# Will this change to a Trainium2 kernel pass its check?

The kernel runs 3 model parts in a row (pythia410, gru, glmedge) on the 8 cores of one Trainium2 chip. It is written with Tile and Bass and kept as a source tree under src/, which a build step joins into one file. The check builds it, runs it in the instruction-level simulator with the race detector on, and compares the outputs with a reference. The source before the change passes.

## The change

~~~diff
--- a/src/schedule.py
+++ b/src/schedule.py
@@ -126,10 +126,11 @@
     e_loads.out_weights(e, S, w.ei, p.xT_done[4])
     yield 0.0
 ORDER = (
-    "LNPFNPLLLO PPTLFFFFFF FFTFFFFFFF BBBKBBBBKB FBOBFFFBFB BFFBBFFLBB BBBFFFMBBF BOBKTBBBBF FBBCBFFBBF BBBBBBGGGL "
-    "GBFGFCKFLT FFCFGFFFFB RFBGBBFBGB BBBBBGBGBB FFBLRFFBRB BBGGBBBRBF KFBFKLRLCF CRRFFFGCF",
-    "GFGGFGFBRF BFBBRBBBBL BBGBFFBFBB GRBFFFBBBB BRBRRBBFFF FFBFGGFRFF BCRFFRGRFC GEGEBGGBEB BEBRERREEE",
-    "RBBBGEBBLR EGEBEBERRR BBBBBEEBBB BRBEBRBBBB ERCECRR",
+    "PLPLNLFOPP TFFFTFFFFF FNFFFFFFBL BBBBBBBBBF OBFFFFFFBB BBBFBBFBBF FBFBBBBFBB LBFBBKTFBM BCBBBBFBBB FOFGGGBGGF "
+    "FTCKFFCFFF FGFBFRFBBB GBFBBBBGBB GBBBFGBFRB FBBRGBLBLG BBFRBFBFKF CGKRFRLRFC LFFC",
+    "FFBFFRFFGB BGRBBBBGBF GBLBBBBFFG BRBGFFBLFB BLBBBRBRRB FEBLFEGGEE RKFCRFFCEE FRRFGGEEGE FKFFFGFBGB BBRRRBEBRE "
+    "BBGBBRBG",
+    "BERRREBBBE EBBBBRBBBR BBBBBEBERC CERR",
 )
 def parts(w):
     chains = dict(P=prepares(w), N=norm(w.L, w.p, w.k, w.ring, w.X, 1), F=fronts(w), B=backs(w), C=close(w), T=late_sends(w), O=others(w), G=gru_steps(w), R=gru_rows(w),
~~~

## Review

The diff replaces the ORDER strings in src/schedule.py, which seem to decide in which order chains named by letters P, N, F, B, C, T, O, G, R, L, K, M, E advance. This look asks how parts builds those chains and how the letters of ORDER are consumed.

~~~text
$ cat -n src/schedule.py | sed -n '90,165p'
90	        yield from e_prepare.keys(w.L, w.e, w.k, w.ring, q)
91	def glm(w):
92	    L, e, k, ring = w.L, w.e, w.k, w.ring
93	    yield from e_project.rms(L, e, w.v, k, ring, w.pid, w.g.yg_in)
94	    yield from e_project.project(L, e, ring)
95	    yield from e_project.rotate(L, e, k, ring)
96	    yield from e_attend.scores(L, e, k, ring)
97	    yield from e_attend.soft(L, e, k, ring)
98	    yield from e_attend.mix(L, e, ring, w.X)
99	    yield from output(L, e, k, ring, w.X, w.S, w.pid, w.y2d)
100	def later_loads(w):
101	    S, p, g, e = w.S, w.p, w.g, w.e
102	    S.lane.wait(p.xs_in[0])
103	    S.longest = 512
104	    loads.up_weights(p, S, w.pi)
105	    S.lane.wait(p.land_in[0])
106	    yield 0.0
107	    loads.down_weights(p, S, w.pi)
108	    yield 0.0
109	    g_loads.recurrent(g, S, w.gi, w.pid)
110	    yield 0.0
111	    loads.columns(p, S, w.pi, w.pid)
112	    for q in range(2):
113	        e_loads.keys(e, S, w.ei, q)
114	    yield 0.0
115	    g_loads.mlp(g, S, w.gi)
116	    yield 0.0
117	    for q in range(2, 6):
118	        e_loads.keys(e, S, w.ei, q)
119	        yield 0.0
120	    e_loads.kv_weights(e, S, w.ei)
121	    yield 0.0
122	    e_loads.values(e, S, w.ei)
123	    yield 0.0
124	    e_loads.q_weights(e, S, w.ei, p.xT_in[4], p.xT_done[3])
125	    yield 0.0
126	    e_loads.out_weights(e, S, w.ei, p.xT_done[4])
127	    yield 0.0
128	ORDER = (
129	    "LNPFNPLLLO PPTLFFFFFF FFTFFFFFFF BBBKBBBBKB FBOBFFFBFB BFFBBFFLBB BBBFFFMBBF BOBKTBBBBF FBBCBFFBBF BBBBBBGGGL "
130	    "GBFGFCKFLT FFCFGFFFFB RFBGBBFBGB BBBBBGBGBB FFBLRFFBRB BBGGBBBRBF KFBFKLRLCF CRRFFFGCF",
131	    "GFGGFGFBRF BFBBRBBBBL BBGBFFBFBB GRBFFFBBBB BRBRRBBFFF FFBFGGFRFF BCRFFRGRFC GEGEBGGBEB BEBRERREEE",
132	    "RBBBGEBBLR EGEBEBERRR BBBBBEEBBB BRBEBRBBBB ERCECRR",
133	)
134	def parts(w):
135	    chains = dict(P=prepares(w), N=norm(w.L, w.p, w.k, w.ring, w.X, 1), F=fronts(w), B=backs(w), C=close(w), T=late_sends(w), O=others(w), G=gru_steps(w), R=gru_rows(w),
136	                  M=g_prepare.mlp(w.L, w.g, w.v, w.ring), K=glm_keys(w), E=glm(w), L=later_loads(w))
137	    begin(w)
138	    play(chains, ORDER[0])
139	    yield (*w.y0d[0:3], w.y1d[0])
140	    play(chains, ORDER[1])
141	    yield w.y0d[3], *w.y1d[1:3]
142	    play(chains, ORDER[2])
143	    yield w.y0d[4], *w.y1d[3:5], w.y2d
~~~

The chains are built at lines 134 to 143, three strings are played with yields of output tensors between, and L is later_loads, whose waits at lines 124 and 126 rest on order. This look asks what begin and the other chains of src/schedule.py do at each step.

~~~text
$ cat -n src/schedule.py | sed -n '1,80p'
1	from src.common.weave import play, run
2	from src.glmedge import attend as e_attend
3	from src.glmedge import loads as e_loads
4	from src.glmedge import prepare as e_prepare
5	from src.glmedge import project as e_project
6	from src.glmedge.output import output
7	from src.gru import loads as g_loads
8	from src.gru import mlp as g_mlp
9	from src.gru import prepare as g_prepare
10	from src.gru import steps
11	from src.gru.config import GROUPS
12	from src.pythia410 import attend, loads, prepare
13	from src.pythia410.down import down
14	from src.pythia410.ln import norm, send, spread, warm
15	from src.pythia410.qkv import qkv
16	from src.pythia410.total import total
17	from src.pythia410.up import up
18	def begin(w):
19	    L, S, Q, k, p, ring = w.L, w.S, w.Q, w.k, w.p, w.ring
20	    loads.tokens(p, S, w.pi, w.pid, 0)
21	    loads.tokens(p, S, w.pi, w.pid, 1)
22	    loads.qkv_weights(p, S, w.pi)
23	    loads.vectors(p, Q, w.pi)
24	    loads.small(p, Q, w.pi)
25	    warm(L, k, ring)
26	    run(norm(L, p, k, ring, w.X, 0))
27	    send(p, w.X, 0)
28	def prepares(w):
29	    L, k, p, ring = w.L, w.k, w.p, w.ring
30	    prepare.qkv(L, p, k, ring)
31	    yield 0.0
32	    prepare.angles(L, p, k, ring)
33	    yield 0.0
34	    prepare.up(L, p, ring)
35	    yield 0.0
36	    prepare.constants(L, p, k)
37	    yield 0.0
38	def others(w):
39	    L, k, v, g, e = w.L, w.k, w.v, w.g, w.e
40	    e_prepare.tables(L, e)
41	    g_loads.vectors(v, w.S, w.gi, w.pid)
42	    e_loads.vectors(v, w.S, w.ei)
43	    e_loads.angles(e, w.S, w.ei)
44	    yield 0.0
45	    v.turn(L, w.ring.take(L.pe), k.ident, k.ready)
46	    yield from g_prepare.state(L, g, v, k, w.ring)
47	    yield from e_prepare.rotation(L, e, k)
48	def fronts(w):
49	    L, p, k, ring = w.L, w.p, w.k, w.ring
50	    yield from spread(L, p, 0)
51	    for c in range(5):
52	        yield from qkv(L, p, k, ring, c)
53	        if c < 4:
54	            yield from spread(L, p, c + 1)
55	        yield from up(L, p, ring, c)
56	        for t in (2 * c, 2 * c + 1):
57	            yield from attend.peaks(L, p, k, ring, t)
58	def backs(w):
59	    L, p, k, ring = w.L, w.p, w.k, w.ring
60	    for c in range(5):
61	        for f in (attend.shift, attend.weights, attend.mix):
62	            for t in (2 * c, 2 * c + 1):
63	                yield from f(L, p, k, ring, t)
64	        yield from attend.turn_mix(L, p, k, ring, c)
65	        yield from down(L, p, ring, w.X, c)
66	def late_sends(w):
67	    for c in range(1, 5):
68	        send(w.p, w.X, c, w.p.recv_in[c - 3] if c > 2 else w.p.land_in[0])
69	        yield 0.0
70	def close(w):
71	    for c in range(5):
72	        yield from total(w.L, w.p, w.k, w.ring, w.X, w.S, c, w.y0d)
73	def gru_steps(w):
74	    for c in range(4):
75	        yield from steps.drive(w.L, w.g, w.k, w.p.xg, w.p.xg_in, c)
76	        for s in (2 * c, 2 * c + 1):
77	            yield from steps.step(w.L, w.g, w.X, s)
78	def gru_rows(w):
79	    L, g, ring = w.L, w.g, w.ring
80	    for n, (s0, s1) in enumerate(GROUPS):
~~~

Lines 66 to 69 show T sends chunks 1 to 4, and N is norm with argument 1. In the old ORDER both N letters precede the first T; in the new one the second N comes after two T letters. src/pythia410/ln.py, imported at line 14, holds norm and send: what does each N step write, and what does send read?

~~~text
$ cat -n src/pythia410/ln.py | sed -n '1,80p'
1	from src.common.names import ALU, BF16, P
2	from src.common.pe import turn
3	from src.pythia410.config import EPS, KT, D
4	def norm(L, m, k, ring, X, j):
5	    pe, act, dve = L.pe, L.act, L.dve
6	    e, n = dve.eng, (P, 32)[j]
7	    x = m.xin[0:n, j, :]
8	    dve.wait(*m.x_in[j])
9	    e.bn_stats(m.st[0:n, j, 0, :], x[:, 0:512])
10	    a = dve.mark(e.bn_stats(m.st[0:n, j, 1, :], x[:, 512:1024]))
11	    dve.wait(a)
12	    a = dve.mark(e.bn_aggr(m.mv[0:n, j, :], m.st[0:n, j].rearrange("p a s -> p (a s)")))
13	    dve.wait(a)
14	    a = dve.mark(e.tensor_scalar(m.rs[0:n, j:j + 1], m.mv[0:n, j, 1:2], EPS, None, op0=ALU.add))
15	    dve.wait(a)
16	    a = dve.mark(e.reciprocal(m.rs[0:n, j:j + 1], m.rs[0:n, j:j + 1]))
17	    act.wait(a)
18	    a = act.mark(act.eng.sqrt(m.rs[0:n, j:j + 1], m.rs[0:n, j:j + 1]))
19	    dve.wait(a)
20	    a = dve.mark(e.tensor_scalar(m.xh[0:n, j, :], x, m.mv[0:n, j, 0:1], m.rs[0:n, j:j + 1], op0=ALU.subtract, op1=ALU.mult))
21	    yield 0.0
22	    bank = ring.take(pe)
23	    pe.wait(a, k.ready)
24	    tx = bank.bf16(BF16, KT, n)
25	    for i in range(KT):
26	        ins = turn(pe, tx[:, i, :], m.xh[0:n, j, i:D:KT], k.ident)
27	    m.xh_done[j] = b = pe.mark(ins)
28	    act.wait(b)
29	    for i, c in enumerate(range(4) if j == 0 else (4,)):
30	        m.xs_in[c] = act.mark(act.eng.copy(m.xs[:, c], tx[:, :, 32 * i:32 * i + 32]))
31	    bank.free = (m.xs_in[c],)
32	    yield 0.3
33	def warm(L, k, ring):
34	    bank = ring.take(L.pe)
35	    L.pe.wait(k.ready)
36	    for _ in range(16):
37	        ins = L.pe.eng.matmul(bank.f32(4, P), k.ident[:], k.ones[:].unsqueeze(1).to_broadcast([P, 4, P]), start=True, stop=True)
38	    bank.free = (L.pe.mark(ins),)
39	def send(m, X, c, *after):
40	    m.land_in[c], _ = X.xhat.gather(m.land[:, c % 3], m.xs[:, c], "R p k t -> S p R k t", m.xs_in[c], *after)
41	def spread(L, m, c):
42	    dve = L.dve
43	    dve.wait(m.land_in[c], m.xT_done.get(c - 2))
44	    dst = m.xT[c % 2][:].rearrange("p k (r t) -> p r k t", t=32)
45	    m.xT_in[c] = dve.mark(dve.eng.tensor_copy(dst, m.land[:, c % 3]))
46	    yield 0.0
~~~

The order of letters is consumed by play, imported at line 1 of src/schedule.py from src/common/weave.py. This look asks how play treats letters, exhausted chains and leftover steps.

~~~text
$ grep -rnE . src/common/weave.py
1:def run(*stages):
2:    for s in stages:
3:        for _ in s:
4:            pass
5:def play(chains, order):
6:    for letter in order.replace(" ", ""):
7:        next(chains[letter], None)
~~~

play only calls next per letter, so counts of yields decide where each chain stands; norm sets xs_in[4] in its second N step, line 30, and only T4 needs chunk 4. Lines 124 and 126 of later_loads take xT_done, which the chains must have set earlier. Where are those marks set, and how many yields does each F and B step hold?

~~~text
$ grep -rnE 'yield|xT_done|xT_in|recv_in|land_in|for .* in |ring\.take' src/pythia410
src/pythia410/down.py:6:    for dd in range(CORES // 2):
src/pythia410/down.py:7:        bank = ring.take(pe)
src/pythia410/down.py:9:        pe.wait(m.mixT_in[c], m.hid_in[c], *m.wdn_in)
src/pythia410/down.py:10:        for a in range(2):
src/pythia410/down.py:12:            ins = chain(pe, s[:, a, :], [(m.wo[:, cols], m.mixT[:, r, :])] + [(m.wdn[:, i, cols], m.hid[:, r, i, :]) for i in range(4)])
src/pythia410/down.py:14:                yield 0.62
src/pythia410/down.py:19:        yield 0.62
src/pythia410/down.py:21:    m.recv_in[c], m.part_sent = X.part.swap(m.recv[:], m.part[:], "R p S t -> S p R t", m.part_in[c], m.xg_in.get(c - 1))
src/pythia410/down.py:22:    yield 0.0
src/pythia410/config.py:9:    cols = {N + k: (None, ALL) for k in ("w_q", "w_k", "w_v", "w_up")}
src/pythia410/config.py:10:    rows = {N + k: (ALL, None) for k in ("w_o", "w_down")}
src/pythia410/config.py:11:    vecs = {N + k: (ALL,) for k in ("b_q", "b_k", "b_v", "b_o", "b_up", "b_down")}
src/pythia410/total.py:6:    bank = ring.take(pe)
src/pythia410/total.py:8:    pe.wait(m.xc_in, m.recv_in[c])
src/pythia410/total.py:9:    for j in range(2):
src/pythia410/total.py:11:    for i in range(CORES):
src/pythia410/total.py:22:    yield 1.1
src/pythia410/total.py:23:    bank = ring.take(pe)
src/pythia410/total.py:26:    for j in range(2):
src/pythia410/total.py:34:    yield 0.13
src/pythia410/rope.py:5:    cos, sin = (m.cs[:, a, :, t].unsqueeze(1).to_broadcast([P, 4, 8]) for a in (0, 1))
src/pythia410/rope.py:7:    for a, (u, w) in enumerate(((lo, cos), (hi, sin), (hi, cos), (lo, sin))):
src/pythia410/plan.py:20:    for n, name in enumerate(("xin", "xh")):
src/pythia410/plan.py:24:    m.xh_done, m.x_in, m.xs_in, m.land_in, m.xT_in, m.xT_done = {}, {}, {}, {}, {}, {}
src/pythia410/plan.py:26:    m.mix_free, m.mixT_in, m.mixT_free, m.xb_free, m.hid_in, m.hid_free = [None] * 2, {}, [None] * 2, [None] * 2, {}, [None] * 2
src/pythia410/plan.py:27:    m.part_in, m.part_sent, m.mix_in, m.recv_in, m.y_read, m.rows_sent, m.xg_in = {}, None, {}, {}, None, (), {}
src/pythia410/ln.py:21:    yield 0.0
src/pythia410/ln.py:22:    bank = ring.take(pe)
src/pythia410/ln.py:25:    for i in range(KT):
src/pythia410/ln.py:29:    for i, c in enumerate(range(4) if j == 0 else (4,)):
src/pythia410/ln.py:32:    yield 0.3
src/pythia410/ln.py:34:    bank = ring.take(L.pe)
src/pythia410/ln.py:36:    for _ in range(16):
src/pythia410/ln.py:40:    m.land_in[c], _ = X.xhat.gather(m.land[:, c % 3], m.xs[:, c], "R p k t -> S p R k t", m.xs_in[c], *after)
src/pythia410/ln.py:43:    dve.wait(m.land_in[c], m.xT_done.get(c - 2))
src/pythia410/ln.py:45:    m.xT_in[c] = dve.mark(dve.eng.tensor_copy(dst, m.land[:, c % 3]))
src/pythia410/ln.py:46:    yield 0.0
src/pythia410/up.py:8:    for hh in range(2):
src/pythia410/up.py:9:        bank = ring.take(pe)
src/pythia410/up.py:11:        pe.wait(m.xT_in[c], m.wup_ready)
(92 lines in all)
~~~

The listing stopped at 40 of 92 lines, so the line that sets xT_done[c] and the yields of up, qkv and attend are not shown. It shows down.py holding a bank from line 7 across the yield at line 14, so ring order now matters: how does ring.take hand out banks in src/common, and what does it do with a bank not yet free?

~~~text
$ grep -rnE . src/common/banks.py
1:from src.common.names import F32, P
2:class Bank:
3:    def __init__(self, tensor):
4:        self.t, self.free = tensor, ()
5:    def f32(self, *shape):
6:        return self._view(self.t[:, :], shape)
7:    def bf16(self, dtype, *shape):
8:        return self._view(self.t[:, :].bitcast(dtype), shape)
9:    @staticmethod
10:    def _view(ap, shape):
11:        n = 1
12:        for k in shape:
13:            n *= k
14:        ap = ap[:, 0:n]
15:        if len(shape) == 1:
16:            return ap
17:        names = " ".join(f"d{i}" for i in range(len(shape)))
18:        return ap.rearrange(f"p ({names}) -> p {names}", **{f"d{i}": k for i, k in enumerate(shape)})
19:class Ring:
20:    def __init__(self, banks):
21:        self.banks, self.k = banks, 0
22:    def take(self, pe):
23:        for _ in self.banks:
24:            bank = self.banks[self.k % len(self.banks)]
25:            self.k += 1
26:            if bank.free is not None:
27:                pe.wait(*bank.free)
28:                bank.free = None
29:                return bank
30:        raise RuntimeError("every bank is held")
31:def all_banks(nc, stack):
32:    return [Bank(stack.enter_context(nc.psum_tensor(f"bank{k}", [P, 512], F32))) for k in range(8)]
~~~

banks.py lines 23 to 30 skip a held bank and wait on the freed one, so a changed order cannot hand out a held bank. The F and B chains hand data through src/pythia410/attend.py, imported by src/schedule.py, so B steps may now precede F steps or trail them by too much. How many yields have peaks, shift, weights, mix and turn_mix, and which buffers carry guards?

~~~text
$ cat -n src/pythia410/attend.py | sed -n '1,80p'
1	from src.common.names import ACT, ALU, AX, BF16, P
2	from src.common.pe import turn
3	from src.pythia410.config import SCALE
4	def peaks(L, m, k, ring, t):
5	    pe, dve, j, ts = L.pe, L.dve, t % 2, slice(t * P, (t + 1) * P)
6	    nk = (t + 1) * P
7	    n_c = -(-nk // 512)
8	    for h in range(2):
9	        for c in range(n_c):
10	            n = min(512, nk - c * 512)
11	            bank = ring.take(pe)
12	            s = bank.f32(n)
13	            pe.wait(m.qk_in[t])
14	            ins = pe.eng.matmul(s, m.qk[0:64, h, ts], m.qk[0:64, 2 + h, c * 512:c * 512 + n], start=True, stop=(c < n_c - 1))
15	            if c == n_c - 1:
16	                ins = pe.eng.matmul(s[:, n - P:n], k.ident[:], k.mask[:, 0, :], start=False, stop=True)
17	            a = pe.mark(ins)
18	            dve.wait(a, m.nm_free[j])
19	            if n_c == 1:
20	                b = dve.mark(dve.eng.tensor_reduce(m.nm[:, j, h:h + 1], s, axis=AX.X, op=ALU.max, negate=True))
21	            else:
22	                b = dve.mark(dve.eng.tensor_reduce(m.mx[:, j, h, c:c + 1], s, axis=AX.X, op=ALU.max))
23	            bank.free = (b,)
24	            if n_c > 1 and c == n_c - 1:
25	                dve.wait(b)
26	                b = dve.mark(dve.eng.tensor_reduce(m.nm[:, j, h:h + 1], m.mx[:, j, h, 0:n_c], axis=AX.X, op=ALU.max, negate=True))
27	            m.nm_in[t] = b
28	            yield 0.03 + n * 0.0005
29	def shift(L, m, k, ring, t):
30	    pe, act, j, ts = L.pe, L.act, t % 2, slice(t * P, (t + 1) * P)
31	    bank = ring.take(pe)
32	    pe.wait(m.nm_in[t])
33	    out = bank.bf16(BF16, P)[64:66, :]
34	    m.nm_free[j] = a = pe.mark(turn(pe, out, m.nm[:, j, :], k.ident))
35	    act.wait(a)
36	    m.nm_in[t] = act.mark(act.eng.copy(m.qk[64:66, 0:2, ts], out.unsqueeze(1).to_broadcast([2, 2, P])))
37	    bank.free = (m.nm_in[t],)
38	    yield 0.07
39	def weights(L, m, k, ring, t):
40	    pe, act, ts = L.pe, L.act, slice(t * P, (t + 1) * P)
41	    for h in range(2):
42	        slot = 2 * (t % 2) + h
43	        for j0 in range(0, t + 1, 4):
44	            jn = min(4, t + 1 - j0)
45	            bank = ring.take(pe)
46	            s = bank.f32(jn, P)
47	            pe.wait(m.nm_in[t], m.ones_in)
48	            for j in range(j0, j0 + jn):
49	                ins = pe.eng.matmul(s[:, j - j0, :], m.qk[0:66, 2 + h, j * P:(j + 1) * P], m.qk[0:66, h, ts], start=True, stop=(j != t))
50	                if j == t:
51	                    ins = pe.eng.matmul(s[:, j - j0, :], k.ident[:], k.mask[:, 1, :], start=False, stop=True)
52	            a = pe.mark(ins)
53	            act.wait(a, m.pT_free[slot], m.xh_done[0], m.xh_done[1])
54	            m.pT_in[slot] = act.mark(act.eng.activation(m.pT[:, slot, j0:j0 + jn, :], s, ACT.Exp, scale=SCALE))
55	            bank.free = (m.pT_in[slot],)
56	            yield 0.06 * jn
57	def mix(L, m, k, ring, t):
58	    pe, dve, r = L.pe, L.dve, t % 2
59	    bank = ring.take(pe)
60	    o = bank.f32(2, 65)
61	    for h in range(2):
62	        slot = 2 * r + h
63	        pe.wait(m.pT_in[slot], m.v_in[t], m.ones_in)
64	        for j in range(t + 1):
65	            ins = pe.eng.matmul(o[:, h, :], m.pT[:, slot, j, :], m.va[:, j, h, :], start=(j == 0), stop=(j == t))
66	        m.pT_free[slot] = a = pe.mark(ins)
67	        if h == 0:
68	            yield 0.055 * (t + 1)
69	    dve.wait(a)
70	    b = dve.mark(dve.eng.reciprocal(m.rc[:, r, :], o[:, :, 64]))
71	    dve.wait(b, m.mix_free[r])
72	    b = dve.mark(dve.eng.tensor_tensor(m.mix[:, r], o[:, :, 0:64], m.rc[:, r, :].unsqueeze(2).to_broadcast([P, 2, 64]), op=ALU.mult))
73	    bank.free = (b,)
74	    m.mix_in[t] = b
75	    yield 0.055 * (t + 1)
76	def turn_mix(L, m, k, ring, c):
77	    pe, dve = L.pe, L.dve
78	    bank = ring.take(pe)
79	    out = bank.bf16(BF16, 2, P)
80	    for j in range(2):
~~~

attend.py shows 2, 4 or 6 yields for peaks and weights by t, nm_free guarding nm per parity, and shift(t) wanting peaks(t). By these counts each shift still follows its peaks. New E letters begin while many G letters remain, and down.py line 21 uses xg_in.get(c - 1). Where are yg_in and xg_in set and consumed?

~~~text
$ grep -rnE 'yg_in|xg_in|yg_sent|GROUPS|kv_weights|def keys|q_weights' src
src/main.py:30:    w.y1d = [block(nc, w, 1, outs[1][64 * a:64 * b, :]) for a, b in g_config.GROUPS]
src/gru/config.py:3:GROUPS = ((0, 1), (1, 3), (3, 5), (5, 6), (6, 8))
src/gru/mlp.py:63:    dve.wait(a, m.yg_sent, *getattr(m, "y1b_read", ()))
src/gru/mlp.py:67:        m.yg_in, m.yg_sent = X.yg.gather(yg, m.y1b[:, 0:48], "R p t -> S p R t", y)
src/gru/plan.py:16:    m.x1b_sent = m.hid_sent = m.yg_sent = None
src/gru/steps.py:3:def drive(L, m, k, xg, xg_in, c):
src/gru/steps.py:5:    pe.wait(xg_in[c], m.bank_free[c % 2], m.bcol_in, *m.win_in, k.ready)
src/schedule.py:11:from src.gru.config import GROUPS
src/schedule.py:22:    loads.qkv_weights(p, S, w.pi)
src/schedule.py:75:        yield from steps.drive(w.L, w.g, w.k, w.p.xg, w.p.xg_in, c)
src/schedule.py:80:    for n, (s0, s1) in enumerate(GROUPS):
src/schedule.py:86:            yield from g_mlp.project(L, g, w.v, ring, w.X, w.p.odd, *GROUPS[3])
src/schedule.py:93:    yield from e_project.rms(L, e, w.v, k, ring, w.pid, w.g.yg_in)
src/schedule.py:120:    e_loads.kv_weights(e, S, w.ei)
src/schedule.py:124:    e_loads.q_weights(e, S, w.ei, p.xT_in[4], p.xT_done[3])
src/pythia410/down.py:21:    m.recv_in[c], m.part_sent = X.part.swap(m.recv[:], m.part[:], "R p S t -> S p R t", m.part_in[c], m.xg_in.get(c - 1))
src/pythia410/total.py:17:        m.xg_in[c], m.odd_sent = X.odd.gather(m.xg[:, :, c * P:(c + 1) * P], m.odd[:, c, :], "R p t -> S p R t", o)
src/pythia410/plan.py:27:    m.part_in, m.part_sent, m.mix_in, m.recv_in, m.y_read, m.rows_sent, m.xg_in = {}, None, {}, {}, None, (), {}
src/pythia410/loads.py:15:def qkv_weights(m, stream, i):
src/glmedge/output.py:8:    pe.wait(m.mixg_in, m.wo_in)
src/glmedge/project.py:5:def rms(L, m, v, k, ring, pid, yg_in):
src/glmedge/project.py:7:    act.wait(yg_in)
src/glmedge/prepare.py:27:def keys(L, m, k, ring, q):
src/glmedge/loads.py:7:def keys(m, stream, i, q):
src/glmedge/loads.py:13:def kv_weights(m, stream, i):
src/glmedge/loads.py:15:def q_weights(m, stream, i, *free):
src/glmedge/attend.py:71:    m.mixg_in, m.mixb_sent = X.mix.gather(m.mixg[:], m.mixb[:].rearrange("p g b -> p (g b)"), "R p x -> S p R x", a)
~~~

xg_in is set in the first step of total, line 17, so each down swap after that of chunk 0 still sees it; yg_in is set at src/gru/mlp.py line 67 and taken by E at its first step. The new ORDER starts E after 13 R letters, the old one after 17. For which row group, and at which R step, is yg_in set?

~~~text
$ cat -n src/gru/mlp.py | sed -n '1,75p'
1	from src.common.names import ACT, ALU, P
2	from src.common.norms import rsqrt
3	from src.common.pe import chain
4	from src.gru.config import B, EPS, KT
5	def project(L, m, v, ring, X, odd, s0, s1):
6	    pe, dve, n = L.pe, L.dve, (s1 - s0) * B
7	    bank = ring.take(pe)
8	    pe.wait(m.h_in[s1], m.wo_in)
9	    out = bank.f32(s1 - s0, B)
10	    done = pe.mark(chain(pe, out, [(m.wo[:, i, :], m.hT[:, s0 + 1:s1 + 1, i, :]) for i in range(KT)]))
11	    dve.wait(done, v.ready, m.x1b_sent)
12	    x, x1 = odd.rearrange("p c t -> p (c t)")[:, s0 * B:s1 * B], m.x1[:, s0 * B:s1 * B]
13	    a = dve.mark(dve.eng.scalar_tensor_tensor(m.x1b[:, 0:n], bank.f32(n), v.f32("g_b_o"), x, op0=ALU.add, op1=ALU.add))
14	    b = dve.mark(dve.eng.scalar_tensor_tensor(x1, bank.f32(n), v.f32("g_b_o"), x, op0=ALU.add, op1=ALU.add))
15	    bank.free = (b,)
16	    m.turn += 1
17	    m.xa_in, m.x1b_sent = X.x1.gather(m.xa[:, m.turn % 2, :, 0:n], m.x1b[:, 0:n], "R p t -> S p R t", a)
18	    yield 8 * (0.004 + n * 0.00047)
19	def norm(L, m, k, ring, s0, s1):
20	    pe, act, dve, n = L.pe, L.act, L.dve, (s1 - s0) * B
21	    bank = ring.take(pe)
22	    pe.wait(m.xa_in, k.ready)
23	    xa = m.xa[:, m.turn % 2, :, 0:n]
24	    a = pe.mark(chain(pe, bank.f32(n), [(k.avg[:], xa[:, i, :]) for i in range(KT)]))
25	    c, sq = m.cc[:, :, 0:n], m.sq[:, :, 0:n]
26	    dve.wait(a)
27	    a = dve.mark(dve.eng.tensor_tensor(c, xa, bank.f32(n).unsqueeze(1).to_broadcast([P, KT, n]), op=ALU.subtract))
28	    bank.free = (a,)
29	    act.wait(a)
30	    b = act.mark(act.eng.square(sq, c))
31	    yield 8 * (0.004 + n * 0.00047)
32	    bank = ring.take(pe)
33	    pe.wait(b)
34	    b = pe.mark(chain(pe, bank.f32(n), [(k.avg[:], m.sq[:, i, 0:n]) for i in range(KT)]))
35	    dve.wait(b)
36	    read, r = rsqrt(dve, dve, m.rs[:, 2, 0:n], bank.f32(n), EPS, [m.rs[:, i, 0:n] for i in range(3)])
37	    bank.free = (read,)
38	    dve.wait(r)
39	    m.norm_in = dve.mark(dve.eng.tensor_tensor(sq, c, m.rs[:, 2, 0:n].unsqueeze(1).to_broadcast([P, KT, n]), op=ALU.mult))
40	    yield 8 * (0.004 + n * 0.00047)
41	def widen(L, m, ring, X, s0, s1):
42	    pe, act, n = L.pe, L.act, (s1 - s0) * B
43	    bank = ring.take(pe)
44	    pe.wait(m.norm_in, m.wup_ready)
45	    out = bank.f32(2, n)
46	    for u in range(2):
47	        ins = chain(pe, out[:, u, :], [(m.wup[:, i, u * P:(u + 1) * P], m.sq[:, i, 0:n]) for i in range(KT)])
48	    a = pe.mark(ins)
49	    act.wait(a, m.hid_sent)
50	    for u in range(2):
51	        ins = act.eng.activation(m.hid[:, u, 0:n], out[:, u, :], ACT.Relu, bias=m.bup[:, u:u + 1])
52	    a = act.mark(ins)
53	    bank.free = (a,)
54	    m.hg_turn = 1 - m.hg_turn
55	    m.hg_in, m.hid_sent = X.hid.gather(m.hg[:, m.hg_turn, :, :, 0:n], m.hid[:, :, 0:n], "R p u t -> S p R u t", a)
56	    yield 16 * (0.004 + n * 0.00047)
57	def narrow(L, m, v, k, ring, X, S, y1d, yg, s0, s1):
58	    pe, act, dve, n = L.pe, L.act, L.dve, (s1 - s0) * B
59	    bank = ring.take(pe)
60	    pe.wait(m.hg_in, m.wdn_in)
61	    hg = m.hg[:, m.hg_turn]
62	    a = pe.mark(chain(pe, bank.f32(n), [(m.wdn[:, i, :], hg[:, i // 2, i % 2, 0:n]) for i in range(2 * KT)]))
63	    dve.wait(a, m.yg_sent, *getattr(m, "y1b_read", ()))
64	    y = dve.mark(dve.eng.scalar_tensor_tensor(m.y1b[:, 0:n], bank.f32(n), v.f32("g_b_mdown"), m.x1[:, s0 * B:s1 * B], op0=ALU.add, op1=ALU.add))
65	    bank.free = (y,)
66	    if s0 == 0:
67	        m.yg_in, m.yg_sent = X.yg.gather(yg, m.y1b[:, 0:48], "R p t -> S p R t", y)
68	    yield 16 * (0.004 + n * 0.00047)
69	    bank = ring.take(pe)
70	    pe.wait(y)
71	    out = bank.t[:, :].bitcast(m.y1b.dtype)[0:n, 0:P]
72	    b = pe.mark(pe.eng.transpose(out, m.y1b[:, 0:n], k.ident[:]))
73	    m.y1b_read = (b,)
74	    act.wait(b, *m.rows_sent)
75	    r = act.mark(act.eng.copy(m.rows[0:n, :], out))
~~~

mlp.py line 66 ties yg_in to the group starting at step 0, so E starts after it is set. In the new ORDER, L10 (kv_weights), L11 (values), L12 and L13 run before the K letters K5 and K6, unlike before. Which tiles do the loads of keys, kv, values, q and out weights fill, and on which waits?

~~~text
$ cat -n src/glmedge/loads.py | sed -n '1,50p'
1	from src.common.names import P
2	def vectors(v, stream, i):
3	    v.load(stream, "e_g_a", i["g_a"][:])
4	def angles(m, stream, i):
5	    m.cs_in = [stream.load(m.csb[r:64:2, a:a + 1], i[k].rearrange("o n -> n o"), m.cs_clear)
6	               for a, k in enumerate(("cos", "sin")) for r in range(2)]
7	def keys(m, stream, i, q):
8	    src = i["k_past"].rearrange("b o (s j) e -> s (b o) j e", s=P)[:, 4 * q:4 * q + 4]
9	    m.kc_in[q] = stream.load(m.kc[:, q % 2], src, m.kc_free[q % 2])
10	def values(m, stream, i):
11	    src = i["v_past"].rearrange("b o (s j) e -> s (b o) j e", s=P)
12	    m.vc_in = [stream.load(m.vc[:, 12 * a:12 * a + 12], src[:, 12 * a:12 * a + 12]) for a in range(2)]
13	def kv_weights(m, stream, i):
14	    m.wkv_in = [stream.load(m.wkv[:, :, a * P:(a + 1) * P], i[k].rearrange("(k p) c -> p k c", p=P)) for a, k in enumerate(("w_k", "w_v"))]
15	def q_weights(m, stream, i, *free):
16	    src = i["w_q"].rearrange("(k p) c -> p k c", p=P)
17	    m.wq_in = [stream.load(m.wq[:, 8 * a:8 * a + 8, :], src[:, 8 * a:8 * a + 8, :], *free, longest=1024) for a in range(2)]
18	def out_weights(m, stream, i, *free):
19	    m.wo_in = stream.load(m.wo[:], i["w_o"].rearrange("(k p) c -> p k c", p=P), *free)
~~~

kc is guarded by kc_free per parity, and the new letters keep keys(q+2) after K step q, given one yield per q, which is likely; of the other four, q_weights and out_weights pass on the free waits given to them, kv_weights and values pass none. Two orders stay open: L4, loads.columns, now follows P3 and P4, and T3 now follows F30. What does columns fill for whom, and how many yields have qkv and up?

~~~text
$ grep -rnE 'qkv\.py.*|yield [^0]|yield 0\.[1-9]|yield 0\.0[0-9]*$|def columns|def qkv|def up|xc_in|for hh|stream\.load|for x in|wup_ready' src/pythia410
src/pythia410/down.py:14:                yield 0.62
src/pythia410/down.py:19:        yield 0.62
src/pythia410/down.py:22:    yield 0.0
src/pythia410/total.py:8:    pe.wait(m.xc_in, m.recv_in[c])
src/pythia410/total.py:22:    yield 1.1
src/pythia410/total.py:34:    yield 0.13
src/pythia410/ln.py:21:    yield 0.0
src/pythia410/ln.py:32:    yield 0.3
src/pythia410/ln.py:46:    yield 0.0
src/pythia410/up.py:6:def up(L, m, ring, c):
src/pythia410/up.py:8:    for hh in range(2):
src/pythia410/up.py:11:        pe.wait(m.xT_in[c], m.wup_ready)
src/pythia410/up.py:16:                yield 1.0
src/pythia410/up.py:34:        yield 1.0
src/pythia410/prepare.py:25:def qkv(L, m, k, ring):
src/pythia410/prepare.py:37:def up(L, m, ring):
src/pythia410/prepare.py:51:    m.wup_ready = fold(dve, m.wup, m.vec[:, 16:16 + KT], a, m.vec_ready)
src/pythia410/loads.py:5:    m.vec_in = [stream.load(m.vecb[:, at:at + n], i[name].rearrange("(p k) -> p k", p=P)) for name, at, n in cols]
src/pythia410/loads.py:8:        m.brow_in = stream.load(m.brow[:, a, :], i[k].rearrange("(o p) -> o p", o=1))
src/pythia410/loads.py:10:    m.csr_in = [stream.load(m.csr[:, a, :], i[k].rearrange("(t p) n -> t (p n)", p=P)) for a, k in enumerate(("cos", "sin"))]
src/pythia410/loads.py:14:    m.x_in[j] = [stream.load(m.xin[at:at + 32, j, :], x[c, bass.ds(pid * 32, 32), :]) for c, at in own]
src/pythia410/loads.py:15:def qkv_weights(m, stream, i):
src/pythia410/loads.py:16:    m.wqkv_in = [stream.load(m.wqkv[:, :, a * P:(a + 1) * P], i[k].rearrange("(p k) c -> p k c", p=P)) for a, k in enumerate(("w_q", "w_k", "w_v"))]
src/pythia410/loads.py:17:def up_weights(m, stream, i):
src/pythia410/loads.py:18:    m.wup_in = [stream.load(m.wup[:, 4 * a:4 * a + 4, :], i["w_up"].rearrange("(p k) c -> p k c", p=P)[:, 4 * a:4 * a + 4, :]) for a in range(2)]
src/pythia410/loads.py:20:    m.wdn_in = [stream.load(m.wo[:], i["w_o"][:, :]), stream.load(m.wdn[:], i["w_down"].rearrange("(p k) c -> p k c", p=P))]
src/pythia410/loads.py:21:def columns(m, stream, i, pid):
src/pythia410/loads.py:22:    m.xc_in = stream.load(m.xc[:], i["x"].rearrange("(t p) c -> p t c", p=P)[:, :, bass.ds(pid * P, P)])
src/pythia410/attend.py:38:    yield 0.07
src/pythia410/attend.py:87:    yield 0.13
src/pythia410/qkv.py:5:def qkv(L, m, k, ring, c):
src/pythia410/qkv.py:20:        yield 1.5
src/pythia410/qkv.py:32:        yield 0.25
~~~

columns fills xc, which total reads after L4, so P3 loses nothing; up has four yields, and with 81 F letters qkv has four, so spread of chunk 3 is F32, after T3 at F30. Open: which bytes the late loads share with earlier tiles. What does src/main.py around line 30, where y1d is built, do with memory and the three yields?

~~~text
$ cat -n src/main.py | sed -n '20,85p'
20	from src.pythia410 import plan as p_plan
21	CHANNELS = dict(xhat=5, part=2, odd=4, state=2, x1=2, hid=2, yg=1, mix=1)
22	def input_shard_spec():
23	    return p_config.spec() | g_config.spec() | e_config.spec()
24	def tile_stack_pythia410_gru_glmedge_kernel(tc, ins, outs):
25	    nc = tc.nc
26	    w = SimpleNamespace(pid=nc.partition_id())
27	    w.pi, w.gi, w.ei = ({n.removeprefix(c): a for n, a in ins.items() if n.startswith(c)} for c in (p_config.N, g_config.N, e_config.N))
28	    w.rows_of = {}
29	    w.y0d = [block(nc, w, 0, outs[0][256 * c:256 * c + 256, :]) for c in range(5)]
30	    w.y1d = [block(nc, w, 1, outs[1][64 * a:64 * b, :]) for a, b in g_config.GROUPS]
31	    w.y2d = block(nc, w, 2, outs[2][:, :])
32	    base = -(-nc.sbuf_base // 32) * 32
33	    with nc.sbuf_tensor("arena", [P, SIZE // 2], BF16), ExitStack() as stack:
34	        A = Arena(nc, base)
35	        fixed, at = A.table("k", consts.table() + vector_table(), 0)
36	        w.k = SimpleNamespace(**fixed)
37	        w.p, _, at = p_plan.place(A, at)
38	        w.g, at = g_plan.place(A, at)
39	        w.e, at = e_plan.place(A, at)
40	        print("arena end", at, "of", SIZE)
41	        banks = all_banks(nc, stack)
42	        w.ring, w.g.banks = Ring(banks[0:6]), banks[6:8]
43	        tensors = [r.t for r in banks] + [t for m in (w.k, w.p, w.g, w.e) for t in vars(m).values() if hasattr(t, "manual_sbuf_range")]
44	        store(tc, w, schedule.parts(w), tensors)
45	def block(nc, w, n, dst):
46	    d = nc.dram_tensor(f"rows_{len(w.rows_of)}_of_{n}", list(dst.shape), BF16)
47	    w.rows_of[d.name] = dst
48	    return d
49	def start(tc, w):
50	    w.L = L = Lanes(tc)
51	    w.S, w.Q = Stream(tc, L.sp, "w", 16), Stream(tc, L.act, "v", 12)
52	    w.X = SimpleNamespace(**{n: Channel(tc, L, n, d) for n, d in CHANNELS.items()}, first=ToFirst(tc, L, "first", 3, ("y0", "y1", "y2")))
53	    w.v = Vectors(w.k)
54	    w.hello = hello(tc, L)
55	    w.k.ready = consts.make(L, w.k)
56	def store(tc, w, parts, tensors):
57	    fin, rows_in, more = tc.alloc_semaphore("fin"), tc.alloc_semaphore("rows_in"), True
58	    while more:
59	        done, before = {}, lengths(tc.nc)
60	        with tc.tile_critical(done=done):
61	            if not hasattr(w, "L"):
62	                start(tc, w)
63	            rows = next(parts)
64	            more = not any(d is w.y2d for d in rows)
65	            close(w.L, fin)
66	            if not more:
67	                for n in CHANNELS:
68	                    getattr(w.X, n).settle(w.L.pool)
69	                w.L.pool.wait(*w.hello)
70	            w.L.sp.wait(*w.p.rows_sent, *w.g.rows_sent, *w.e.y2_sent)
71	            w.S.settle()
72	            w.L.sp.eng.nop().then_inc(rows_in, 1)
73	            w.X.first.settle()
74	            w.L.pool.eng.nop().then_inc(rows_in, 1)
75	            done[fin, 5] = touched(tc.nc, before, tensors)
76	            done[rows_in, 2] = touched(tc.nc, before, (*w.y0d, *w.y1d, w.y2d))
77	        with tc.If(w.pid == 0):
78	            for d in rows:
79	                tc.nc.sync.dma_start(out=w.rows_of[d.name], in_=d[:, :], max_dma_last_dim=512 if more else 4096)
~~~

main.py lines 32 to 44 place the tiles of k by A.table and those of the three parts by their plan files in one arena, with the PSUM banks apart, and its lines did not show which bytes late loads share; line 63 takes one part per critical block, and line 42 gives the ring six banks. Open: arena overlap, the step at which E needs K6, and semaphore reuse in Channel and Stream. Does the changed kernel pass the check?

## Verdict

1. The change alters ORDER alone; play (weave.py 5-7) emits one generator step per letter.
2. T before N2: send (ln.py 39-40) needs xs_in[4] only for T4; xs_in[0..3] come from begin. Closed.
3. T3 and T4 need recv_in[0] and recv_in[1], set in B20 and B40 (down.py 21); they stand after B30 and B40. Spread of chunk 3 is F32, T3 follows F30. Closed.
4. shift(t) needs peaks(t), and peaks(t+2) must follow shift(t) (attend.py 18, 34): shift4 B41 after F43 (needs F40), shift7 B66 after F63 (needs F61), shift9 B90 after F81. Closed.
5. down's swap needs xg_in[c-1], set in total's first step (total.py 17): C1 follows B32, before B40; C7 follows B88. Closed.
6. L13 moves to after F70. up of chunk 4 ends at F69, so xT_done[4] is likely final; the line that sets it was not read.
7. keys loads: L8 follows K3, L9 follows K4, matching kc_free (loads.py 9), if each q is one yield. Likely.
8. Ring.take skips held banks (banks.py 23-30). Closed.
9. Open: nine E letters now precede K6, and the step where scores need all keys was not read; arena overlaps and semaphore reuse in Channel and Stream were not read either. The risk that weighs most is E before K6; K6 stands before E10, so it likely holds.

Forecast: passes.

## The check

~~~text
tile_stack_pythia410_gru_glmedge.py: 40 modules, 1328 lines
Relative error of output 0 in the simulator: 3.752e-03
Relative error of output 1 in the simulator: 5.029e-03
Relative error of output 2 in the simulator: 5.997e-03
1 passed
~~~

## What the pass rests on

The changed kernel passed with one check passed. L13 now comes after F70, near the end of up for chunk 4, so its wait on xT_done[4] likely carries the move. The line setting xT_done was not read: where is it set, and where do the plans place xT and its neighbours?

~~~text
$ grep -rnE 'xT_done|xT\b|"xT|\bwo\b|"wo"|def place|over|kT_in' src
src/gru/mlp.py:10:    done = pe.mark(chain(pe, out, [(m.wo[:, i, :], m.hT[:, s0 + 1:s1 + 1, i, :]) for i in range(KT)]))
src/gru/plan.py:6:    return [("win", (P, KT, 3, P), BF16), ("wbk", (P, KT, 3, P), BF16), ("wo", (P, KT, P), BF16), ("wup", (P, KT, 2 * P), BF16),
src/gru/plan.py:12:def place(arena, at):
src/gru/loads.py:15:                                   for w, k in ((m.wo, "w_o"), (m.wup, "w_mup"), (m.wdn, "w_mdown")))
src/schedule.py:124:    e_loads.q_weights(e, S, w.ei, p.xT_in[4], p.xT_done[3])
src/schedule.py:126:    e_loads.out_weights(e, S, w.ei, p.xT_done[4])
src/common/arena.py:7:    def place(self, name, shape, dtype, at, life):
src/pythia410/down.py:12:            ins = chain(pe, s[:, a, :], [(m.wo[:, cols], m.mixT[:, r, :])] + [(m.wdn[:, i, cols], m.hid[:, r, i, :]) for i in range(4)])
src/pythia410/plan.py:5:    return [("land", (P, 3, CORES, KT, 32), BF16, (0, 3)), ("xT1", (P, KT, CH), BF16, (0, 3)), ("xT0", (P, KT, CH), BF16), ("wqkv", (P, KT, 384), BF16), ("wup", (P, KT, 512), BF16), ("xb", (P, 2, 2, CH), BF16), ("sq", (P, 2, 2, CH), BF16), ("tn", (P, 2, 2, CH), BF16)]
src/pythia410/plan.py:10:            ("wdn", (P, 4, D), BF16), ("wo", (P, D), BF16), ("qk", (66, 4, T), BF16), ("va", (P, NT, 2, 65), BF16),
src/pythia410/plan.py:12:            ("mix", (P, 2, 2, 64), BF16), ("mixT", (P, 2, CH), BF16), ("hid", (P, 2, 4, CH), BF16),
src/pythia410/plan.py:16:def place(arena, at):
src/pythia410/plan.py:23:    m.xT = [m.xT0, m.xT1]
src/pythia410/plan.py:24:    m.xh_done, m.x_in, m.xs_in, m.land_in, m.xT_in, m.xT_done = {}, {}, {}, {}, {}, {}
src/pythia410/ln.py:43:    dve.wait(m.land_in[c], m.xT_done.get(c - 2))
src/pythia410/ln.py:44:    dst = m.xT[c % 2][:].rearrange("p k (r t) -> p r k t", t=32)
src/pythia410/up.py:14:            ins = chain(pe, s[:, a, :], [(m.wup[:, i, h:512:4], m.xT[c % 2][:, i, :]) for i in range(KT)])
src/pythia410/up.py:18:        m.xT_done[c] = done
src/pythia410/loads.py:20:    m.wdn_in = [stream.load(m.wo[:], i["w_o"][:, :]), stream.load(m.wdn[:], i["w_down"].rearrange("(p k) c -> p k c", p=P))]
src/pythia410/attend.py:85:    m.mixT_in[c] = dve.mark(dve.eng.tensor_copy(m.mixT[:, c % 2, :], out.rearrange("p j t -> p (j t)")))
src/pythia410/qkv.py:12:        m.wqkv_done = a = pe.mark(chain(pe, bank.f32(384), [(m.xT[c % 2][:, i, j * P:(j + 1) * P], m.wqkv[:, i, :]) for i in range(KT)]))
src/build.py:181:    def place(name):
src/glmedge/output.py:10:        pairs = [(m.wo[:, i, c * P:(c + 1) * P], m.mixg[:, 2 * (i // G):2 * (i // G) + 2, (i % G) * B:(i % G + 1) * B]) for i in range(KT)]
src/glmedge/plan.py:13:def place(arena, at):
src/glmedge/plan.py:20:    t["wo"] = arena.place("e_wo", (P, KT, 256), BF16, arena.at("p_wup"), (5, 9))
src/glmedge/prepare.py:37:    m.kT_in = lane.mark((lane.eng.copy if q % 2 else lane.eng.tensor_copy)(dst, out))
src/glmedge/prepare.py:38:    m.kT_ins = getattr(m, "kT_ins", []) + [m.kT_in]
src/glmedge/prepare.py:39:    bank.free = (m.kT_in,)
src/glmedge/loads.py:19:    m.wo_in = stream.load(m.wo[:], i["w_o"].rearrange("(k p) c -> p k c", p=P), *free)
src/glmedge/attend.py:11:    pe.wait(m.qT_in, *m.kT_ins)
~~~

xT_done is set at up.py line 18, and glmedge/plan.py line 20 places e_wo at p_wup, so L13 overwrites weights that up reads; R stores on the same lane might order it too. A rival is the swap at down.py line 21 with xg_in.get(c - 1). What else orders that swap?

~~~text
$ cat -n src/pythia410/down.py | sed -n '1,22p'
1	from src.common.names import CORES, P
2	from src.common.pe import chain
3	from src.pythia410.config import CH
4	def down(L, m, ring, X, c):
5	    pe, act, r = L.pe, L.act, c % 2
6	    for dd in range(CORES // 2):
7	        bank = ring.take(pe)
8	        s = bank.f32(2, CH)
9	        pe.wait(m.mixT_in[c], m.hid_in[c], *m.wdn_in)
10	        for a in range(2):
11	            cols = slice((2 * dd + a) * P, (2 * dd + a + 1) * P)
12	            ins = chain(pe, s[:, a, :], [(m.wo[:, cols], m.mixT[:, r, :])] + [(m.wdn[:, i, cols], m.hid[:, r, i, :]) for i in range(4)])
13	            if a == 0:
14	                yield 0.62
15	        b = pe.mark(ins)
16	        act.wait(b, m.part_sent, m.cs_in)
17	        m.part_in[c] = act.mark(act.eng.copy(m.part[:, 2 * dd:2 * dd + 2, :], s))
18	        bank.free = (m.part_in[c],)
19	        yield 0.62
20	    m.mixT_free[r] = m.hid_free[r] = b
21	    m.recv_in[c], m.part_sent = X.part.swap(m.recv[:], m.part[:], "R p S t -> S p R t", m.part_in[c], m.xg_in.get(c - 1))
22	    yield 0.0
~~~

The swap at down.py line 21 overwrites recv on other cores, and total waits on recv_in[c] at line 8, before xg_in is set at line 17. What exactly does total read, and on which engine, before the gather that sets xg_in?

~~~text
$ cat -n src/pythia410/total.py | sed -n '1,34p'
1	from src.common.names import ACT, ALU, BF16, CORES, P
2	from src.common.pe import turn
3	from src.pythia410.config import CH
4	def total(L, m, k, ring, X, S, c, y0d):
5	    pe, act, dve = L.pe, L.act, L.dve
6	    bank = ring.take(pe)
7	    s = bank.f32(CH)
8	    pe.wait(m.xc_in, m.recv_in[c])
9	    for j in range(2):
10	        pe.eng.matmul(s[:, j * P:(j + 1) * P], m.xc[:, 2 * c + j, :], k.ident[:], start=(j == 0), stop=False)
11	    for i in range(CORES):
12	        ins = pe.eng.matmul(s, k.ident[:], m.recv[:, i, :], start=False, stop=(i == CORES - 1))
13	    a = pe.mark(ins)
14	    if c < 4:
15	        dve.wait(a)
16	        o = dve.mark(dve.eng.tensor_scalar(m.odd[:, c, :], s[:, 1:CH:2], m.bout[:], None, op0=ALU.add))
17	        m.xg_in[c], m.odd_sent = X.odd.gather(m.xg[:, :, c * P:(c + 1) * P], m.odd[:, c, :], "R p t -> S p R t", o)
18	        act.wait(o)
19	    act.wait(a, m.y_read)
20	    y = act.mark(act.eng.activation(m.y0T[:], s, ACT.Identity, bias=m.bout[:]))
21	    bank.free = (y,)
22	    yield 1.1
23	    bank = ring.take(pe)
24	    pe.wait(y)
25	    out = bank.bf16(BF16, 2, P)
26	    for j in range(2):
27	        ins = turn(pe, out[:, j, :], m.y0T[:, j * P:(j + 1) * P], k.ident)
28	    m.y_read = b = pe.mark(ins)
29	    act.wait(b, *m.rows_sent)
30	    r = act.mark(act.eng.copy(m.rowsT[:], out))
31	    bank.free = (r,)
32	    dst = y0d[c].rearrange("(j p) (r c) -> p j r c", p=P, c=P)
33	    m.rows_sent = S.store(dst[:, :, 0, :], m.rowsT[:], r), X.first.send("y0", lambda rank: dst[:, :, rank, :], m.rowsT[:], r)
34	    yield 0.13
~~~

total reads recv on the PE at line 12 before the odd gather at line 17 sets xg_in, and the swap at down.py line 21 waits on part_in and xg_in. The two files did not show which engine issues a swap: what does Channel, named in main.py line 52, do with the waits?

~~~text
$ grep -rnE 'class Channel|def (gather|swap|settle|_|open|post|send|__init__)|wait_inc|pool|acquire|cc\b|\*after|sems?\[' src/common
src/common/arena.py:5:    def __init__(self, nc, base):
src/common/sections.py:9:    for lane in (lanes.pe, lanes.act, lanes.dve, lanes.pool, lanes.sp):
src/common/banks.py:3:    def __init__(self, tensor):
src/common/banks.py:10:    def _view(ap, shape):
src/common/banks.py:20:    def __init__(self, banks):
src/common/stream.py:2:    def __init__(self, tc, lane, name, depth):
src/common/stream.py:5:    def load(self, dst, src, *after, longest=0):
src/common/stream.py:8:        self.lane.wait(*after)
src/common/stream.py:10:            self.lane.wait((self.sems[i], 16 * turn))
src/common/stream.py:11:        self.lane.eng.dma_start(out=dst, in_=src, max_dma_last_dim=longest or self.longest).then_inc(self.sems[i], 16)
src/common/stream.py:12:        return self.sems[i], 16 * (turn + 1)
src/common/stream.py:13:    def store(self, dst, src, *after):
src/common/stream.py:14:        self.open.append(self.load(dst, src, *after))
src/common/stream.py:16:    def settle(self):
src/common/lanes.py:2:    def __init__(self, tc, eng, name):
src/common/lanes.py:18:    def __init__(self, tc, name=""):
src/common/lanes.py:20:        for k, eng in (("pe", nc.tensor), ("act", nc.scalar), ("dve", nc.vector), ("pool", nc.gpsimd), ("sp", nc.sync)):
src/common/consts.py:5:    pool = L.pool
src/common/consts.py:6:    g = pool.eng
src/common/consts.py:7:    marks = [pool.mark(g.memset(k.ident[:], 0.0)), pool.mark(g.memset(k.mask[:], 0.0))]
src/common/consts.py:10:    pool.wait(*marks)
src/common/consts.py:14:    return pool.mark(ins)
src/common/vectors.py:7:    def __init__(self, t):
src/common/fold.py:2:def fold(lane, w, gain, *after):
src/common/fold.py:3:    lane.wait(*after)
src/common/exchange.py:1:class Channel:
src/common/exchange.py:2:    def __init__(self, tc, lanes, name, depth=2):
src/common/exchange.py:3:        self.pool, self.depth, self.k = lanes.pool, depth, 0
src/common/exchange.py:6:    def gather(self, dst, src, pattern, *after):
src/common/exchange.py:8:    def swap(self, dst, src, pattern, *after):
src/common/exchange.py:10:    def _send(self, dst, src, how, after):
src/common/exchange.py:11:        g, (turn, i) = self.pool.eng, divmod(self.k, self.depth)
src/common/exchange.py:13:        self.pool.wait(*after)
src/common/exchange.py:16:    def settle(self, lane):
src/common/exchange.py:17:        inc = self.pool.eng.remote_dma_broadcast_local_sem_inc
src/common/exchange.py:23:    ins = lanes.pool.eng.remote_sem_update_broadcast(heard, told)
src/common/point.py:6:    def __init__(self, tc, lanes, name, sections, sources):
src/common/point.py:7:        self.pool, self.section, self.open = lanes.pool, 0, 0
src/common/point.py:10:    def send(self, source, block, src, *after):
src/common/point.py:11:        g, sent = self.pool.eng, self.sent[source]
(43 lines in all)
~~~

exchange.py lines 3 and 11 to 13 put the waits of a swap on the pool lane, so an earlier pool wait behind xg_in[0] would order it as well. In the new ORDER three G letters stand before the down swap of chunk 1. Which G step issues the state gather in src/gru/steps.py, and behind which waits?

~~~text
$ cat -n src/gru/steps.py | sed -n '1,70p'
1	from src.common.names import ACT, ALU
2	from src.gru.config import B, KT
3	def drive(L, m, k, xg, xg_in, c):
4	    pe, bank = L.pe, m.banks[c % 2]
5	    pe.wait(xg_in[c], m.bank_free[c % 2], m.bcol_in, *m.win_in, k.ready)
6	    n = 2 * B
7	    bias = m.bcol[:].unsqueeze(2).to_broadcast([128, 3, 2, B])
8	    pe.eng.matmul(bank.f32(3, 2, B), k.ident[:], bias, start=True, stop=False)
9	    for g in range(3):
10	        for i in range(KT):
11	            pe.eng.matmul(bank.f32(4, n)[:, g, :], m.win[:, i, g, :], xg[:, i, c * n:(c + 1) * n], start=False, stop=(g == 2 and i == KT - 1))
12	        yield 0.6
13	def step(L, m, X, s):
14	    pe, act, dve = L.pe, L.act, L.dve
15	    c, e, q = s // 2, dve.eng, m.banks[s // 2 % 2].f32(4, 2, B)[:, :, s % 2, :]
16	    pe.wait(m.h_in[s], *m.wbk_in)
17	    for g in range(3):
18	        for i in range(KT):
19	            ins = pe.eng.matmul(q[:, (0, 1, 3)[g], :], m.wbk[:, i, g, :], m.hT[:, s, i, :], start=False, stop=False, skip_group_check=True)
20	    done = pe.mark(ins)
21	    yield 0.8
22	    act.wait(done, m.th_free)
23	    t = act.mark(act.eng.activation(m.th[:].rearrange("p (a b) -> p a b", a=2), q[:, 0:2, :], ACT.Tanh, scale=0.5))
24	    dve.wait(t)
25	    a = dve.mark(e.scalar_tensor_tensor(m.rb[:], m.th[:, 0:B], 1.0, q[:, 3, :], op0=ALU.add, op1=ALU.mult))
26	    dve.wait(a)
27	    m.bank_free[c % 2] = a = dve.mark(e.scalar_tensor_tensor(m.rb[:], m.rb[:], 0.5, q[:, 2, :], op0=ALU.mult, op1=ALU.add))
28	    act.wait(a)
29	    n = act.mark(act.eng.activation(m.nt[:], m.rb[:], ACT.Tanh))
30	    z = dve.mark(e.tensor_scalar(m.z[:], m.th[:, B:2 * B], 0.5, 0.5, op0=ALU.mult, op1=ALU.add))
31	    dve.wait(z)
32	    m.th_free = dve.mark(e.tensor_scalar(m.u[:], m.z[:], -1.0, 1.0, op0=ALU.mult, op1=ALU.add))
33	    v = dve.mark(e.tensor_tensor(m.v[:], m.z[:], m.state[:], op=ALU.mult))
34	    dve.wait(n, m.th_free)
35	    w = dve.mark(e.tensor_tensor(m.w[:], m.nt[:], m.u[:], op=ALU.mult))
36	    dve.wait(w, v, m.sent[s % 2])
37	    out = dve.mark(e.tensor_tensor(m.mine[:, s % 2, :], m.w[:], m.v[:], op=ALU.add))
38	    dve.mark(e.tensor_tensor(m.state[:], m.w[:], m.v[:], op=ALU.add))
39	    m.h_in[s + 1], m.sent[s % 2] = X.state.gather(m.hT[:, s + 1], m.mine[:, s % 2, :], "R p t -> S p R t", out)
40	    yield 0.0
~~~

steps.py shows drive with three yields and the state gather in the second step yield, so it falls on G5, while the swap of chunk 1 stands after G3. No earlier pool wait seen there carries xg_in[0]. Taking xg_in.get(c - 1) out of down.py line 21 asks: does the new order still need that wait before recv is overwritten?

The wait on xg_in.get(c - 1) in the swap at down.py line 21 holds a core's part for chunk c back until the cores have gathered odd for chunk c - 1, which follows their PE reads of recv in total, line 12. recv has no second buffer. The new ORDER puts C1 at B32 and the swap of chunk 1 at B40, with G5, the first state gather, after it. Without the wait nothing seen orders a remote core's read of recv before the write of the next part, so a data race on recv should be reported.

~~~diff
--- a/src/pythia410/down.py
+++ b/src/pythia410/down.py
@@ -18,6 +18,6 @@
         bank.free = (m.part_in[c],)
         yield 0.62
     m.mixT_free[r] = m.hid_free[r] = b
-    m.recv_in[c], m.part_sent = X.part.swap(m.recv[:], m.part[:], "R p S t -> S p R t", m.part_in[c], m.xg_in.get(c - 1))
+    m.recv_in[c], m.part_sent = X.part.swap(m.recv[:], m.part[:], "R p S t -> S p R t", m.part_in[c])
     yield 0.0
 
~~~

Data race: the race detector likely raises RaceCondition on recv, between PE reads in total of chunk 0 and the remote write of the swap of chunk 1, on one or more workers.

~~~text
tile_stack_pythia410_gru_glmedge.py: 40 modules, 1328 lines
E   concourse.bass_interp.WorkerRaceCondition: Worker process crashed during simulation: 1 (exit code 1), 2 (exit code 1), 3 (exit code 1), 4 (exit code 1), 6 (exit code 1), 7 (exit code 1), 8 (exit code 1)
E   Worker 1 raised bass_rust.RaceCondition: Multi-core race on timed_kernel/p_recv_142: prior op issued by core 0, current op issued by core 3 (detected on core 0)
E   WRITE(timed_kernel/p_recv_142) without proper synchronization with prior op READ(timed_kernel/p_recv_142) which is core 0 PE instruction #382, but this WRITE is only synchronized with core 0 PE instructions through #283.
E   Prior Instruction I-1118 :  PE Matmult out=[dt.float32@bank3_set:[[512, 128], [1, 256]]] in=[dt.bfloat16@timed_kernel/p_recv_142_set+768:[[2048, 128], [1, 256]], dt.bfloat16@timed_kernel/k_ident_101_set:[[128, 128], [1, 128]]] start_tensor_calc=False stop_tensor_calc=False tile_size=(128, 128) tile_position=(0, 0)  layer=timed_kernel
E   Current Instruction I-1248 :  PL RemoteDMABroadcastHostgenTriggerAnt wait:S[lane_act]>=42 out=[dt.bfloat16@timed_kernel/p_recv_142_set:[[2048, 128], [1, 2048]]] in=[dt.bfloat16@timed_kernel/p_part_141_set:[[2048, 128], [1, 2048]]] contiguous_bytes=512 remote_sem=147 remote_sem_name=part_arrive1 local_sem_update=SyncUpdate(sync_type='semaphore', id=149, ant_name='part_sent1', update_mode='sem-add-imm', update_value=16, update_reg=None) src_stride_d=512 src_stride_i=262144 src_stride_j=0 dst_stride_s=512 dst_stride_i=262144 dst_stride_j=0 dim_i=128 dim_j=1 dst_shared=False cce=0 cce_dtype=0 replica_group_size=8 port_peer_only=False  layer=timed_kernel
E   Prior READ AP: PhysicalAccessPattern(ap=[[2048, 128], [1, 256]], offset=768, dtype=dt.bfloat16, dynamic_ap_info=None, memref='timed_kernel/p_recv_142', memsetref='timed_kernel/p_recv_142_set', shape_register=None, bass_ap=None)
E   Current WRITE AP: PhysicalAccessPattern(ap=[[2048, 128], [1, 256]], offset=768, dtype=dt.bfloat16, dynamic_ap_info=None, memref='timed_kernel/p_recv_142', memsetref='timed_kernel/p_recv_142_set', shape_register=None, bass_ap=None)
E   Shadow view of prior READ:744
E   Shadow view of current WRITE:744
E   Prior Instruction Traceback:
E     File "test_sim_stack_pythia410_gru_glmedge.py", line 1161, in test_tile_stack_pythia410_gru_glmedge
E       _rtest()
E     File "test_sim_stack_pythia410_gru_glmedge.py", line 867, in test_tile_stack_pythia410_gru_glmedge
E       _ret = tile_stack_pythia410_gru_glmedge_kernel(tc, ins, outs)
E     File "src/main.py:44, in tile_stack_pythia410_gru_glmedge_kernel
E       store(tc, w, schedule__parts(w), tensors)
E     File "src/main.py:63, in store
E       rows = next(parts)
E     File "src/schedule.py:139, in schedule__parts
E       common_weave__play(chains, schedule__ORDER[0])
E     File "src/common/weave.py:7, in common_weave__play
E       next(chains[letter], None)
E     File "src/schedule.py:72, in schedule__close
E       yield from pythia410_total__total(w.L, w.p, w.k, w.ring, w.X, w.S, c, w.y0d)
E     File "src/pythia410/total.py:12, in pythia410_total__total
E       ins = pe.eng.matmul(s, k.ident[:], m.recv[:, i, :], start=False, stop=(i == common_names__CORES - 1))
E   Current Instruction Traceback:
E     File "test_sim_stack_pythia410_gru_glmedge.py", line 1161, in test_tile_stack_pythia410_gru_glmedge
E       _rtest()
E     File "test_sim_stack_pythia410_gru_glmedge.py", line 867, in test_tile_stack_pythia410_gru_glmedge
E       _ret = tile_stack_pythia410_gru_glmedge_kernel(tc, ins, outs)
E     File "src/main.py:44, in tile_stack_pythia410_gru_glmedge_kernel
E       store(tc, w, schedule__parts(w), tensors)
E     File "src/main.py:63, in store
E       rows = next(parts)
E     File "src/schedule.py:139, in schedule__parts
E       common_weave__play(chains, schedule__ORDER[0])
E     File "src/common/weave.py:7, in common_weave__play
E       next(chains[letter], None)
E     File "src/schedule.py:65, in schedule__backs
...
E       ins = g.remote_dma_broadcast_einops(dst, src, remote_sem=self.arrive[i], local_sem=self.sent[i], **how)
E     File "concourse/bass.py", line 830, in remote_dma_broadcast_einops
E   (The other workers' errors are in this exception's `raised`, and on stderr.)
1 failed
~~~

## Why

The change only re-interleaves generator steps, and the changed kernel passed. One guard it leaves standing is the wait on xg_in.get(c - 1) in the swap at src/pythia410/down.py line 21. In src/pythia410/total.py the odd gather at line 17 sets xg_in, after the PE matmuls read recv at line 12, and C1 stands before B40, the swap of chunk 1. With only that wait removed, the run ended in RaceCondition: a write to p_recv issued by core 3 was not synchronized with core 0's matmul read. The old ORDER was not run without it, and the runs do not isolate why other moved letters, such as L13, are safe. In these runs the swap into recv held with its wait on the previous chunk's xg_in and raced without it.

Read before the verdict: src/schedule.py:90-165, src/schedule.py:1-80, src/pythia410/ln.py:1-80, src/pythia410/attend.py:1-80, src/gru/mlp.py:1-75, src/glmedge/loads.py:1-50, src/main.py:20-85.
